# Will this change to a Trainium2 kernel pass its check?

The kernel runs 3 model parts in a row (vith, minicpm2, bitnet) on the 8 cores of one Trainium2 chip. It is written with Tile and Bass and kept as a source tree under src/, which a build step joins into one file. The check builds it, runs it in the instruction-level simulator with the race detector on, and compares the outputs with a reference. The source before the change passes.

## The change

~~~diff
--- a/src/bitnet/attention.py
+++ b/src/bitnet/attention.py
@@ -17,7 +17,8 @@
     nc.vector.tensor_copy(cols[:], ps)
     qk = k.bank("mm", (P, c.HEADS + KV, SEQ))
     nc.tensor.matmul(qk, lhsT=k.buf("b_rope")[:], rhs=cols[:, : c.HEADS + KV, :], start=True, stop=True)
-    nc.vector.tensor_copy(turned[:], qk)
+    nc.vector.tensor_scalar_mul(turned[:, : c.HEADS, :], qk[:, : c.HEADS, :], c.SCALE)
+    nc.scalar.copy(turned[:, c.HEADS :, :], qk[:, c.HEADS :, :])
 def grouped(v):
     return v.unsqueeze(2).broadcast_to([P, KV, GROUP, SEQ])
 def by_group(v):
@@ -29,54 +30,59 @@
     cols = k.bank("sc", (PAST, c.HEADS, SEQ))
     for at, heads, b in pairs():
         nc.tensor.matmul(cols[:, heads, b], lhsT=kT[:, at, :], rhs=q[:, heads, b], start=True, stop=True)
+    new = k.scratch((P, c.HEADS, SEQ), F32, "row32", 3)
+    nc.gpsimd.tensor_mul(by_group(new[:]), by_group(q), grouped(k.buf("b_turned")[:, c.HEADS :, :]))
     flat = k.scratch((PAST, c.HEADS, SEQ), F32, "row32", 3)
     nc.vector.tensor_copy(flat[:], cols)
-    new = k.scratch((P, c.HEADS, SEQ), F32, "row32", 3)
-    nc.gpsimd.tensor_mul(by_group(new[:]), by_group(q), grouped(k.buf("b_turned")[:, c.HEADS :, :]))
     rows = k.bank("sc", (HALF, 2, PAST + 1))
     flat, new = (t[:].rearrange("p h b -> p (h b)") for t in (flat, new))
-    for i in range(2):
-        here = slice(i * HALF, (i + 1) * HALF)
+    halves = [slice(i * HALF, (i + 1) * HALF) for i in range(2)]
+    for i, here in enumerate(halves):
+        nc.tensor.matmul(rows[:, i, PAST:], lhsT=new[:, here], rhs=k.buf("ones32")[:, :1], start=True, stop=True)
+    for i, here in enumerate(halves):
         nc.tensor.transpose(rows[:, i, :PAST], flat[:, here], k.buf("ident32")[:])
-        nc.tensor.matmul(rows[:, i, PAST:], lhsT=new[:, here], rhs=k.buf("ones32")[:, :1], start=True, stop=True)
     return rows
 def softmax(k, rows):
     nc = k.nc
     low = k.scratch((HALF, 2), F32, "b_low", 1)
-    nc.vector.tensor_reduce(low[:], rows, AX.X, ALU.max)
-    nc.vector.tensor_scalar_mul(low[:], low[:], -c.SCALE)
-    p = k.scratch((HALF, 2, PAST + 1), F32, "row32", 3)
-    total = k.scratch((HALF, 2), F32, "b_total", 1)
+    nc.vector.tensor_reduce(low[:], rows, AX.X, ALU.max, negate=True)
+    p = k.scratch((HALF, 2, PAST + 1), BF16, "p", 3)
+    inv = k.scratch((HALF, 2), F32, "b_total", 1)
     for i in range(2):
-        nc.scalar.activation(p[:, i, :], rows[:, i, :], ACT.Exp, bias=low[:, i : i + 1], scale=c.SCALE, accum_out=total[:, i : i + 1])
-    nc.vector.reciprocal(total[:], total[:])
-    nc.vector.tensor_mul(p[:], p[:], total[:].unsqueeze(2).broadcast_to([HALF, 2, PAST + 1]))
-    return p
-def mix(k, p):
+        nc.scalar.activation(p[:, i, :], rows[:, i, :], ACT.Exp, bias=low[:, i : i + 1], accum_out=inv[:, i : i + 1])
+    nc.vector.reciprocal(inv[:], inv[:])
+    return p, inv
+def spread(k, name, column, dtype):
+    nc = k.nc
+    ident, ones = (("ident32", "ones32") if dtype == F32 else ("ident", "ones"))
+    out = k.bank("mm", (P, 2, HALF))
+    for i in range(2):
+        diag = k.scratch((HALF, HALF), dtype, name, 2)
+        nc.scalar.mul(diag[:], k.buf(ident)[:HALF, :HALF], column[:, i : i + 1])
+        nc.tensor.matmul(out[:, i, :], lhsT=k.buf(ones)[:HALF, :], rhs=diag[:], start=True, stop=True)
+    return out.rearrange("p a b -> p (a b)").rearrange("p (h b) -> p h b", b=SEQ)
+def mix(k, p, inv):
     nc, v = k.nc, k.buf("b_vn")
-    half = k.scratch((HALF, 2, PAST), BF16, "p", 3)
-    nc.vector.tensor_copy(half[:], p[:, :, :PAST])
-    diag = k.scratch((HALF, 2, HALF), BF16, "p", 3)
     turned = k.bank("tr", (PAST, 2, HALF), BF16)
-    spread = k.bank("st", (P, 2, HALF))
     for i in range(2):
-        nc.tensor.transpose(turned[:, i, :], half[:, i, :], k.buf("ident")[:HALF, :HALF])
-        nc.gpsimd.tensor_scalar_mul(diag[:, i, :], k.buf("ident")[:HALF, :HALF], p[:, i, PAST:])
-        nc.tensor.matmul(spread[:, i, :], lhsT=k.buf("ones")[:HALF, :], rhs=diag[:, i, :], start=True, stop=True)
-    pT = k.scratch((PAST, c.HEADS, SEQ), BF16, "p", 3)
+        nc.tensor.transpose(turned[:, i, :], p[:, i, :PAST], k.buf("ident")[:HALF, :HALF])
+    pT = k.scratch((PAST, c.HEADS, SEQ), BF16, "pT", 3)
     nc.vector.tensor_copy(pT[:].rearrange("p h b -> p (h b)"), turned.rearrange("p a b -> p (a b)"))
-    new = k.scratch((P, c.HEADS, SEQ), F32, "row32", 3)
-    spread = spread.rearrange("p a b -> p (a b)").rearrange("p (h b) -> p h b", b=SEQ)
-    nc.vector.tensor_mul(by_group(new[:]), by_group(spread), grouped(k.buf("b_cols")[:, c.HEADS + KV :, :]))
     acc = k.bank("ac", (c.HD, c.HEADS, SEQ))
     for at, heads, b in pairs():
         nc.tensor.matmul(acc[:, heads, b], lhsT=v[:, at, :], rhs=pT[:, heads, b], start=True, stop=True)
-    nc.vector.tensor_add(k.buf("b_mix")[:], acc, new[:])
+    last = k.scratch((HALF, 2), F32, "b_last", 1)
+    nc.vector.tensor_copy(last[:], p[:, :, PAST])
+    new = k.scratch((P, c.HEADS, SEQ), F32, "row32", 3)
+    nc.vector.tensor_mul(by_group(new[:]), by_group(spread(k, "b_diag", last, BF16)), grouped(k.buf("b_cols")[:, c.HEADS + KV :, :]))
+    share = spread(k, "b_diag32", inv, F32)
+    nc.vector.tensor_add(new[:], acc, new[:])
+    nc.vector.tensor_mul(k.buf("b_mix")[:], new[:], share)
 def run(k, between):
     turn_heads(k)
     rows = scores(k)
     between()
-    mix(k, softmax(k, rows))
+    mix(k, *softmax(k, rows))
 def send(k):
     flat = k.buf("b_mix")[:].rearrange("p h b -> p (h b)")
     k.wire.send(gather(box(k, "A0", CORES, COLS), flat, "R p f -> S p R f"))
--- a/src/bitnet/ffn.py
+++ b/src/bitnet/ffn.py
@@ -1,7 +1,7 @@
 from src.bitnet.config import C as c
 from src.bitnet.config import FF_LAST, FF_OWN, Q_OWN
 from src.common import root
-from src.common.dims import CORES, F32
+from src.common.dims import ALU, CORES, F32
 from src.common.exchange import box, gather
 from src.common.matmul import accumulate
 def tiles():
@@ -17,10 +17,13 @@
             accumulate(nc, accs[-1][:n, f, :], [(k.buf(w)[:, m, at : at + n], h[:, m, :]) for m in range(c.TILES)])
     gate, rise = accs
     a = k.scratch((c.FF_P, c.FF_TILES, c.T), F32, "row32", 3)
+    b = k.scratch((c.FF_P, c.FF_TILES, c.T), F32, "row32", 3)
     for n, f in parts():
-        nc.vector.tensor_scalar_max(a[:n, f, :], gate[:n, f, :], 0.0)
+        r = k.buf("b_rms")[:n, :].unsqueeze(1).broadcast_to([n, f.stop - f.start, c.T])
+        nc.vector.scalar_tensor_tensor(a[:n, f, :], gate[:n, f, :], 0.0, r, ALU.max, ALU.mult)
         nc.scalar.square(a[:n, f, :], a[:n, f, :])
-        nc.vector.tensor_mul(hid[:n, f, :], a[:n, f, :], rise[:n, f, :])
+        nc.vector.tensor_mul(b[:n, f, :], rise[:n, f, :], r)
+        nc.vector.tensor_mul(hid[:n, f, :], a[:n, f, :], b[:n, f, :])
 def send(k):
     moves, every = [], box(k, "B1", CORES, c.FF_TILES, c.T)
     for n, f in parts():
--- a/src/bitnet/out_proj.py
+++ b/src/bitnet/out_proj.py
@@ -1,10 +1,11 @@
 from src.bitnet.config import C as c
 from src.bitnet.config import Q_OWN, SEQ
-from src.common.dims import ALU, AX, BF16, CORES, F32, P
+from src.common import norms
+from src.common.dims import ACT, ALU, AX, BF16, CORES, F32, P
 from src.common.exchange import SUMS, box, gather
 from src.common.matmul import accumulate
 def load_gain(k):
-    k.nc.sync.dma_start(out=k.buf("b_gm")[:], in_=k.ins["bitnet_g_m"].rearrange("(p k) -> p k", p=P))
+    k.nc.sync.dma_start(out=k.buf("b_gm")[:], in_=k.ins["bitnet_g_m"].partition_broadcast(c.T))
 def project(k):
     nc, mixT, x1 = k.nc, k.buf("b_mixT"), k.buf("b_x1")
     src = box(k, "A0", CORES, c.HEADS, SEQ).rearrange("p r h b -> p h r b")
@@ -15,26 +16,28 @@
     acc = k.bank("mm", (c.T, Q_OWN))
     accumulate(nc, acc, [(mixT[:, h, :], k.buf("b_wo")[:, h, :]) for h in range(c.HEADS)])
     nc.vector.tensor_add(x1[:], acc, box(k, "X", Q_OWN)[: c.T])
-    nc.scalar.copy(k.buf("b_x1h")[:], x1[:])
+    nc.vector.tensor_mul(k.buf("b_x1h")[:], x1[:], k.buf("b_gm")[:])
     sq = k.scratch((c.T, Q_OWN), F32, "row32", 3)
-    nc.vector.scalar_tensor_tensor(sq[:], x1[:], 1.0, x1[:], ALU.mult, ALU.mult, accum_out=k.buf("b_ssq")[:])
+    nc.scalar.activation(sq[:], x1[:], ACT.Square, accum_out=k.buf("b_ssq")[:])
 def send(k):
     rows = gather(box(k, "B0", CORES, Q_OWN)[: c.T], k.buf("b_x1h")[:], "R p n -> S p R n")
     sums = k.buf(f"box_{SUMS}")[: c.T, :].unsqueeze(2)
     k.wire.send(rows, gather(sums, k.buf("b_ssq")[:], "R p n -> S p R n"))
-def normalize(k):
-    nc, h2, h2T = k.nc, k.buf("b_h2"), k.buf("b_h2T")
-    r = k.scratch((c.T, 1), F32, "b_r", 1)
-    nc.vector.tensor_reduce(r[:], k.buf(f"box_{SUMS}")[: c.T, :], AX.X, ALU.add)
-    nc.vector.tensor_scalar(r[:], r[:], 1.0 / c.D, c.EPS, ALU.mult, ALU.add)
-    nc.gpsimd.tensor_tensor(r[:], r[:], k.buf("power")[: c.T, :1], ALU.pow)
-    x1 = box(k, "B0", c.D)[: c.T, :]
-    nc.vector.tensor_scalar_mul(h2[:], x1, r[:])
-    step = c.TILES // 2
-    for a in (0, step):
+def turn(k):
+    nc, rows, cols, step = k.nc, box(k, "B0", c.D)[: c.T, :], k.buf("b_h2T"), c.TILES // 4
+    for n, a in enumerate(range(0, c.TILES, step)):
         ps = k.bank("sc", (P, step, c.T), BF16)
         for i in range(step):
-            nc.tensor.transpose(ps[:, i, :], h2[:, a + i :: c.TILES], k.buf("ident")[: c.T, : c.T])
-        gain = k.buf("b_gm")[:, a : a + step].unsqueeze(2).broadcast_to([P, step, c.T])
-        nc.vector.tensor_mul(h2T[:, a : a + step, :], ps, gain)
+            nc.tensor.transpose(ps[:, i, :], rows[:, a + i :: c.TILES], k.buf("ident")[: c.T, : c.T])
+        k.copy(cols[:, a : a + step, :], ps)
+def inverse_rms(k):
+    nc = k.nc
+    total = k.scratch((c.T, 1), F32, "b_r", 1)
+    nc.vector.tensor_reduce(total[:], k.buf(f"box_{SUMS}")[: c.T, :], AX.X, ALU.add)
+    r = norms.inverse_root(k, total[:], c.D, c.EPS)
+    diag = k.scratch((c.T, c.T), F32, "b_diag32", 2)
+    nc.vector.tensor_scalar_mul(diag[:], k.buf("ident32")[: c.T, : c.T], r)
+    out = k.bank("st", (P, c.T))
+    nc.tensor.matmul(out, lhsT=k.buf("ones32")[: c.T, :], rhs=diag[:], start=True, stop=True)
+    nc.scalar.copy(k.buf("b_rms")[:], out)
 
--- a/src/bitnet/plan.py
+++ b/src/bitnet/plan.py
@@ -5,6 +5,7 @@
 ALL = ("core_a", "core_b", "hbm")
 SHARDS = {f"bitnet_{n}": (None, ALL) for n in ("w_q", "w_k", "w_v", "w_o", "w_gate", "w_up", "w_down")}
 SHARDS |= {f"bitnet_{n}": (ALL, None, None, None) for n in ("k_past", "v_past")}
+SHARDS["bitnet_g_m"] = (ALL,)
 VECTORS = [("bitnet_g_a", c.TILES, P)]
 LOADS = [
     Load("b_wqkv", "bitnet_w_q", cols=(0, Q_OWN)),
@@ -24,7 +25,8 @@
     a.buf("b_wu", (P, c.TILES, FF_OWN), BF16, "m_ffnB2", "b_ffn", over="m_wgu")
     a.buf("b_wd", (c.FF_P, CORES, c.FF_TILES, Q_OWN), BF16, "m_ffnB", "end")
     a.buf("b_rope", (P, P), BF16, "start", "b_attn")
-    a.buf("b_gm", (P, c.TILES), BF16, "start", "b_ffn")
+    a.buf("b_gm", (c.T, Q_OWN), BF16, "start", "b_out")
+    a.buf("b_rms", (P, c.T), F32, "b_out", "b_ffn")
     a.buf("b_cs_row", (2, P), BF16, "start", "v_attn")
     a.buf("b_cs", (P, 2), F32, "start", "v_attn")
     a.buf("b_h", (P, c.TILES, OWN), BF16, "m_ffnB", "b_qkv")
@@ -37,7 +39,6 @@
     a.buf("b_x1", (c.T, Q_OWN), F32, "b_out", "end")
     a.buf("b_x1h", (c.T, Q_OWN), BF16, "b_out", "b_ffn")
     a.buf("b_ssq", (c.T, 1), F32, "b_out", "b_ffn")
-    a.buf("b_h2", (c.T, c.D), BF16, "b_out", "b_ffn")
     a.buf("b_h2T", (P, c.TILES, c.T), BF16, "b_out", "b_ffn")
     a.buf("b_hid", (c.FF_P, c.FF_TILES, c.T), BF16, "b_ffn", "end")
     a.buf("b_y2", (c.T, Q_OWN), BF16, "end", "end")
--- a/src/schedule.py
+++ b/src/schedule.py
@@ -86,7 +86,7 @@
     keys = b_cache.turn_keys(k)
     run(weave(v_ffn.run(k, A), *spread(keys, 3, times=7), (1, call(m_plan.load_out, k, stream, 0), 0)))
     first = chain(call(v_handover.finish, k, A), call(m_plan.load_out, k, stream, 1), m_norm_in.run(k, A))
-    run(weave(v_ffn.run(k, B), *spread(keys, 1, times=8), *spread(first, 6, times=2, count=2), *spread(first, 8)))
+    run(weave(v_ffn.run(k, B), *spread(keys, 1, times=8), (6, first, 0)))
     qkv = chain(m_qkv.heads(k, A), call(v_handover.finish, k, B))
     run(weave(qkv, (1, call(m_plan.load_hidden, k, stream), 0)))
     run(weave(m_attention.run(k, A), *spread(m_norm_in.run(k, B), 1), (3, v_handover.rows(k, A), 0)))
@@ -99,7 +99,7 @@
     ffn = [(2, chain(m_out_proj.project(k, B), call(b_cache.load_values, k, stream)), 0), *spread(second, 3)]
     run(weave(m_ffn.run(k, A), *ffn, (11, call(stream.issue, b_plan.LOADS[3:4], True), 0)))
     first = chain(call(m_handover.finish, k, A), b_norm_in.run(k))
-    ffn = [*spread(first, 6, times=4), (6, call(stream.issue, b_plan.LOADS[4:5], True), 0)]
+    ffn = [(6, first, 0), (6, call(stream.issue, b_plan.LOADS[4:5], True), 0)]
     ffn += [(8, m_handover.turn_rows(k, A), 0), (9, call(b_norm_in.send_rows, k), 0)]
     ffn += [(11, chain(call(b_norm_in.in_order, k), call(b_qkv.run, k), call(b_qkv.send, k)), 0)]
     late = chain(call(b_plan.load_down, k, stream), call(stream.issue, b_plan.LOADS[5:], True))
@@ -114,7 +114,8 @@
     b_out_proj.project(k)
     b_out_proj.send(k)
     keep_warm(k, 16)
-    b_out_proj.normalize(k)
+    b_out_proj.turn(k)
+    b_out_proj.inverse_rms(k)
     m_handover.send_rows(k, B)
     b_ffn.up(k)
     b_ffn.send(k)
~~~

## Review

The change rewrites the bitnet attention, output projection and feed-forward of the kernel and alters two weaves in src/schedule.py. Which files does src/ hold, so that the memory planner, the bank allocator and the scratch pools can be found?

~~~text
$ wc -l src/*
    1 src/NAME
   82 src/bitnet/attention.py
   21 src/bitnet/cache.py
   13 src/bitnet/config.py
   40 src/bitnet/ffn.py
   23 src/bitnet/norm_in.py
   39 src/bitnet/out_proj.py
   49 src/bitnet/plan.py
   23 src/bitnet/qkv.py
   22 src/bitnet/rope.py
  206 src/build.py
   68 src/common/arena.py
   28 src/common/banks.py
   20 src/common/consts.py
   14 src/common/dims.py
   18 src/common/down.py
   54 src/common/exchange.py
   28 src/common/groups.py
   20 src/common/kernel.py
   19 src/common/layer.py
   11 src/common/matmul.py
   52 src/common/norms.py
    4 src/common/order.py
    9 src/common/output.py
   21 src/common/residual.py
   26 src/common/root.py
   63 src/common/softmax.py
   52 src/common/stream.py
   20 src/common/transpose.py
   32 src/common/vectors.py
   29 src/common/weave.py
   30 src/main.py
   22 src/minicpm2/attention.py
    4 src/minicpm2/config.py
   25 src/minicpm2/ffn.py
   14 src/minicpm2/handover.py
    8 src/minicpm2/norm_in.py
   11 src/minicpm2/out_proj.py
   50 src/minicpm2/plan.py
   31 src/minicpm2/qkv.py
   40 src/minicpm2/rope.py
  124 src/schedule.py
   23 src/vith/attention.py
    2 src/vith/config.py
   19 src/vith/ffn.py
   19 src/vith/handover.py
   57 src/vith/norm_in.py
   13 src/vith/out_proj.py
   54 src/vith/plan.py
   28 src/vith/qkv.py
 1681 total
~~~

The listing shows src/common/arena.py (68 lines), src/common/banks.py and src/common/norms.py, which likely hold the memory rules. How does src/common/arena.py place buffers, and how does it decide which of them may share bytes?

~~~text
$ cat -n src/common/arena.py | sed -n '1,68p'
1	import random
2	from dataclasses import dataclass
3	from src.common.dims import P, size
4	LIMIT = 189 * 1024
5	GRAIN = 64
6	ORDERS = 200
7	@dataclass
8	class Buffer:
9	    name: str
10	    shape: tuple
11	    dtype: object
12	    first: int
13	    last: int
14	    over: str = ""
15	    offset: int = -1
16	    held: int = -1
17	    @property
18	    def bytes(self):
19	        n = size(self.dtype)
20	        for d in self.shape[1:]:
21	            n *= d
22	        return -(-n // GRAIN) * GRAIN
23	    def meets(self, other):
24	        return self.first <= max(other.last, other.held) and other.first <= max(self.last, self.held)
25	def fit(order):
26	    done, offsets = [], {}
27	    for b in order:
28	        at = 0
29	        for o in sorted((o for o in done if o.meets(b)), key=lambda o: offsets[o.name]):
30	            if offsets[o.name] - at >= b.bytes:
31	                break
32	            at = max(at, offsets[o.name] + o.bytes)
33	        offsets[b.name] = at
34	        done.append(b)
35	    return offsets
36	class Arena:
37	    def __init__(self, stages):
38	        self.at = {s: i for i, s in enumerate(stages)}
39	        self.buffers, self.tiles, self.pool = {}, {}, None
40	    def buf(self, name, shape, dtype, first, last, over=""):
41	        assert name not in self.buffers and shape[0] <= P, name
42	        b = self.buffers[name] = Buffer(name, tuple(shape), dtype, self.at[first], self.at[last], over)
43	        if over:
44	            base = self.buffers[over]
45	            assert base.last < b.first and b.bytes <= base.bytes, name
46	            base.held = b.last
47	    def solve(self):
48	        rng, best = random.Random(1), None
49	        for n in range(ORDERS):
50	            noise = {b.name: 1 + (0.6 * rng.random() if n else 0) for b in self.buffers.values()}
51	            order = sorted((b for b in self.buffers.values() if not b.over), key=lambda b: (-b.bytes * noise[b.name], b.first, b.name))
52	            offsets = fit(order)
53	            peak = max(offsets[b.name] + b.bytes for b in order)
54	            if best is None or peak < best[0]:
55	                best = (peak, offsets)
56	            if peak <= LIMIT:
57	                break
58	        self.peak = best[0]
59	        assert self.peak <= LIMIT, f"SBUF plan needs {self.peak} bytes"
60	        for b in self.buffers.values():
61	            b.offset = best[1][b.over or b.name]
62	    def open(self, pool):
63	        self.pool = pool
64	    def tile(self, name):
65	        if name not in self.tiles:
66	            b = self.buffers[name]
67	            self.tiles[name] = self.pool.tile(list(b.shape), b.dtype, name=name, tag=name, offset=b.offset)
68	        return self.tiles[name]
~~~

The listing also gives src/common/banks.py with 28 lines, where PSUM banks are likely handed out. How many banks does each of the names mm, sc, tr, st and ac rotate over, and how are views typed?

~~~text
$ cat -n src/common/banks.py | sed -n '1,28p'
1	from concourse import bass
2	from src.common.dims import BANK_F32, F32, P
3	RINGS = {
4	    "mm": 2,
5	    "sc": 3,
6	    "tr": 1,
7	    "ac": 1,
8	    "st": 1,
9	}
10	assert sum(RINGS.values()) == 8
11	class Banks:
12	    def __init__(self, tc, stack):
13	        self.pools = {
14	            name: stack.enter_context(tc.tile_pool(name=f"psum_{name}", bufs=n, space=bass.MemoryType.PSUM))
15	            for name, n in RINGS.items()
16	        }
17	    def take(self, ring, shape, dtype=F32):
18	        cols = 1
19	        for d in shape[1:]:
20	            cols *= d
21	        wide = BANK_F32 if dtype == F32 else 2 * BANK_F32
22	        assert cols <= wide, shape
23	        v = self.pools[ring].tile([P, wide], dtype, name=ring, tag=ring)[: shape[0], :cols]
24	        if len(shape) == 3:
25	            v = v.rearrange("p (a b) -> p a b", a=shape[1])
26	        elif len(shape) == 4:
27	            v = v.rearrange("p (a b c) -> p a b c", a=shape[1], b=shape[2])
28	        return v
~~~

The listing also gives src/common/norms.py with 52 lines; the change calls norms.inverse_root from src/bitnet/out_proj.py. Does that function exist with the signature (k, total, width, eps), and what does it return?

~~~text
$ cat -n src/common/norms.py | sed -n '1,52p'
1	from src.common.dims import ALU, AX, BF16, F32, P
2	from src.common.matmul import accumulate
3	def over_tokens(v, tokens):
4	    return v.unsqueeze(2).broadcast_to([v.shape[0], v.shape[1], tokens])
5	def over_tiles(v, n):
6	    return v.unsqueeze(1).broadcast_to([v.shape[0], n, v.shape[1]])
7	def inverse_root(k, sums, features, eps):
8	    n = sums.shape[0]
9	    v = k.scratch((P, 1), F32, "norm_v", 2)
10	    k.nc.vector.tensor_scalar(v[:n], sums, 1.0 / features, eps, ALU.mult, ALU.add)
11	    r = k.scratch((P, 1), F32, "norm_r", 2)
12	    k.nc.gpsimd.tensor_tensor(r[:n], v[:n], k.buf("power")[:n, :1], ALU.pow)
13	    return r[:n]
14	def spread(k, column):
15	    n = column.shape[0]
16	    diag = k.scratch((P, 32), F32, "norm_diag", 2)
17	    k.nc.vector.tensor_scalar_mul(diag[:n, :n], k.buf("ident32")[:n, :n], column)
18	    yield
19	    out = k.bank("st", (P, n))
20	    k.nc.tensor.matmul(out, lhsT=k.buf("ones32")[:n, :], rhs=diag[:n, :n], start=True, stop=True)
21	    return out
22	def sum_squares(k, sq):
23	    out = k.bank("st", (sq.shape[2], 1))
24	    accumulate(k.nc, out, [(sq[:, i, :], k.buf("ones")[:, :1]) for i in range(sq.shape[1])])
25	    return out
26	def scale_rows(k, sq, features, eps):
27	    yield
28	    r = inverse_root(k, sum_squares(k, sq), features, eps)
29	    return (yield from spread(k, r))
30	def layer_norm(k, out, x, gain, bias, eps):
31	    nc, n, tokens = k.nc, x.shape[1], x.shape[2]
32	    part = k.scratch((P, tokens), F32, "norm_part", 2)
33	    nc.vector.tensor_reduce(part[:], x.rearrange("p m t -> p t m"), AX.X, ALU.add)
34	    yield
35	    sums = k.bank("st", (P, tokens))
36	    nc.tensor.matmul(sums, lhsT=k.buf("ones32")[:], rhs=part[:], start=True, stop=True)
37	    c = k.scratch((P, n, tokens), F32, "norm_c", 2)
38	    nc.vector.scalar_tensor_tensor(c[:], over_tiles(sums, n), -1.0 / (n * P), x, ALU.mult, ALU.add)
39	    sq = k.scratch((P, n, tokens), BF16, "norm_sq", 2)
40	    nc.scalar.square(sq[:], c[:])
41	    nc.vector.tensor_mul(c[:], c[:], over_tokens(gain, tokens))
42	    r = yield from scale_rows(k, sq[:], n * P, eps)
43	    nc.vector.tensor_mul(c[:], c[:], over_tiles(r, n))
44	    nc.vector.tensor_add(out, c[:], over_tokens(bias, tokens))
45	def rms_norm(k, out, x, gain, eps):
46	    nc, n, tokens = k.nc, x.shape[1], x.shape[2]
47	    sq = k.scratch((P, n, tokens), BF16, "norm_sq", 2)
48	    nc.scalar.square(sq[:], x)
49	    c = k.scratch((P, n, tokens), F32, "norm_c", 2)
50	    nc.vector.tensor_mul(c[:], x, over_tokens(gain, tokens))
51	    r = yield from scale_rows(k, sq[:], n * P, eps)
52	    nc.vector.tensor_mul(out, c[:], over_tiles(r, n))
~~~

The arena asserts a 189 KiB peak, the rings are mm 2, sc 3, tr 1, ac 1, st 1, and norms.inverse_root fits the new call. The change resizes b_gm, adds b_rms and drops b_h2 in src/bitnet/plan.py. Which buffers stand there with which stage spans, and which loads?

~~~text
$ cat -n src/bitnet/plan.py | sed -n '1,49p'
1	from src.bitnet.config import C as c
2	from src.bitnet.config import FF_LAST, FF_OWN, KV, KV_OWN, PAIRS, PAST, Q_OWN, SEQ
3	from src.common.dims import BF16, CORES, F32, OWN, P
4	from src.common.stream import Load
5	ALL = ("core_a", "core_b", "hbm")
6	SHARDS = {f"bitnet_{n}": (None, ALL) for n in ("w_q", "w_k", "w_v", "w_o", "w_gate", "w_up", "w_down")}
7	SHARDS |= {f"bitnet_{n}": (ALL, None, None, None) for n in ("k_past", "v_past")}
8	VECTORS = [("bitnet_g_a", c.TILES, P)]
9	LOADS = [
10	    Load("b_wqkv", "bitnet_w_q", cols=(0, Q_OWN)),
11	    Load("b_wqkv", "bitnet_w_k", cols=(Q_OWN, Q_OWN + KV_OWN)),
12	    Load("b_wqkv", "bitnet_w_v", cols=(Q_OWN + KV_OWN, Q_OWN + 2 * KV_OWN)),
13	    Load("b_wo", "bitnet_w_o"),
14	    Load("b_wg", "bitnet_w_gate", "(p k) n -> p k n"),
15	    Load("b_wu", "bitnet_w_up", "(p k) n -> p k n"),
16	]
17	def plan(a):
18	    a.buf("b_kn", (P, PAIRS // 4, 4, c.HD), BF16, "v_attn", "v_ffnB")
19	    a.buf("b_kT", (P, PAIRS, PAST), BF16, "v_ffnA", "b_attn")
20	    a.buf("b_vn", (PAST, PAIRS, c.HD), BF16, "m_ffnA", "b_attn")
21	    a.buf("b_wqkv", (P, c.TILES, Q_OWN + 2 * KV_OWN), BF16, "m_qkvB", "b_qkv")
22	    a.buf("b_wo", (P, c.TILES, Q_OWN), BF16, "m_ffnA2", "b_out")
23	    a.buf("b_wg", (P, c.TILES, FF_OWN), BF16, "m_ffnA2", "b_ffn")
24	    a.buf("b_wu", (P, c.TILES, FF_OWN), BF16, "m_ffnB2", "b_ffn", over="m_wgu")
25	    a.buf("b_wd", (c.FF_P, CORES, c.FF_TILES, Q_OWN), BF16, "m_ffnB", "end")
26	    a.buf("b_rope", (P, P), BF16, "start", "b_attn")
27	    a.buf("b_gm", (P, c.TILES), BF16, "start", "b_ffn")
28	    a.buf("b_cs_row", (2, P), BF16, "start", "v_attn")
29	    a.buf("b_cs", (P, 2), F32, "start", "v_attn")
30	    a.buf("b_h", (P, c.TILES, OWN), BF16, "m_ffnB", "b_qkv")
31	    a.buf("b_hT", (P, c.TILES, c.T), BF16, "m_ffnB", "b_qkv")
32	    a.buf("b_qkv", (c.T, Q_OWN + 2 * KV_OWN), BF16, "m_ffnB", "b_attn")
33	    a.buf("b_cols", (P, c.HEADS + 2 * KV, SEQ), BF16, "b_attn", "b_attn")
34	    a.buf("b_turned", (P, c.HEADS + KV, SEQ), BF16, "b_attn", "b_attn")
35	    a.buf("b_mix", (P, c.HEADS, SEQ), BF16, "b_attn", "b_out")
36	    a.buf("b_mixT", (P, c.HEADS, c.T), BF16, "b_out", "b_out")
37	    a.buf("b_x1", (c.T, Q_OWN), F32, "b_out", "end")
38	    a.buf("b_x1h", (c.T, Q_OWN), BF16, "b_out", "b_ffn")
39	    a.buf("b_ssq", (c.T, 1), F32, "b_out", "b_ffn")
40	    a.buf("b_h2", (c.T, c.D), BF16, "b_out", "b_ffn")
41	    a.buf("b_h2T", (P, c.TILES, c.T), BF16, "b_out", "b_ffn")
42	    a.buf("b_hid", (c.FF_P, c.FF_TILES, c.T), BF16, "b_ffn", "end")
43	    a.buf("b_y2", (c.T, Q_OWN), BF16, "end", "end")
44	def load_down(k, stream):
45	    tile, full = k.buf("b_wd"), c.FF_P * (c.FF_TILES - 1)
46	    rows = k.ins["bitnet_w_down"].rearrange("(r l) n -> r l n", r=CORES)
47	    copies = [(tile[:, :, f, :], rows[:, f * c.FF_P : (f + 1) * c.FF_P, :].rearrange("r p n -> p r n")) for f in range(c.FF_TILES - 1)]
48	    copies.append((tile[:FF_LAST, :, c.FF_TILES - 1, :], rows[:, full:, :].rearrange("r p n -> p r n")))
49	    stream.fill(tile, copies, k.latest)
~~~

The changed weaves replace spread(first, 6, ...) by a single (6, first, 0) entry. How does src/common/weave.py interpret the triple of offset, generator and count, and when is a generator drained?

~~~text
$ cat -n src/common/weave.py | sed -n '1,29p'
1	def run(*stages):
2	    for s in stages:
3	        for _ in s:
4	            pass
5	def chain(*stages):
6	    for s in stages:
7	        yield from s
8	def call(f, *args):
9	    f(*args)
10	    yield
11	def limit(steps, n):
12	    for _ in range(n):
13	        if next(steps, "end") == "end":
14	            return
15	        yield
16	def weave(main, *script):
17	    at = {}
18	    for n, steps, count in script:
19	        at.setdefault(n, []).append((steps, count))
20	    n = 0
21	    for n, _ in enumerate(main, 1):
22	        for steps, count in at.pop(n, ()):
23	            yield from limit(steps, count or 10**6)
24	        yield
25	    for n in sorted(at):
26	        for steps, count in at[n]:
27	            yield from limit(steps, count or 10**6)
28	def spread(steps, first, every=1, times=100, count=1):
29	    return [(first + i * every, steps, count) for i in range(times)]
~~~

The changed turn reads box B0 on the tensor engine before the sums are read. How does src/common/exchange.py place the boxes, signal arrival and make a reader wait for it?

~~~text
$ cat -n src/common/exchange.py | sed -n '1,54p'
1	from dataclasses import dataclass
2	from src.common.dims import BF16, F32, P, WORLD
3	BOXES = {
4	    "A0": (P, 3072),
5	    "A1": (P, 3840),
6	    "B0": (P, 3072),
7	    "B1": (P, 3072),
8	    "X": (P, 320),
9	}
10	SUMS = "sums"
11	def plan(arena, first, last):
12	    for name, (p, cols) in BOXES.items():
13	        arena.buf(f"box_{name}", (p, cols), BF16, first, last)
14	    arena.buf(f"box_{SUMS}", (P, 8), F32, first, last)
15	@dataclass
16	class Move:
17	    out: object
18	    src: object
19	    how: dict
20	def gather(out, src, pattern):
21	    return Move(out, src, dict(repeat=pattern))
22	def scatter(out, src, pattern):
23	    return Move(out, src, dict(rearrange=pattern))
24	class Wire:
25	    def __init__(self, k, stack, sends, dram):
26	        self.dram = {name: k.nc.dram_tensor(name, list(shape), BF16) for name, shape in dram.items()}
27	        boxes = [k.buf(f"box_{name}")[:] for name in (*BOXES, SUMS)]
28	        whole = [t[tuple(slice(None) for _ in t.shape)] for t in self.dram.values()]
29	        self.cc = stack.enter_context(k.tc.collective(replica_groups=WORLD, shared_outs=[*boxes, *whole], sems=sends))
30	        self.sems = list(self.cc.sems)
31	    def take(self):
32	        return self.sems.pop(0)
33	    def send(self, *moves):
34	        sem, total = self.take(), 0
35	        for m in moves:
36	            total += self.cc.remote_dma_broadcast_einops(m.out, m.src, remote_sem=sem, **m.how)
37	        self.cc.wait_inc(sem, total, acquire=[m.out for m in moves])
38	def box(k, name, *dims):
39	    n, letters = 1, "abcd"[: len(dims)]
40	    for d in dims:
41	        n *= d
42	    v = k.buf(f"box_{name}")[:, :n]
43	    if len(dims) == 1:
44	        return v
45	    sizes = dict(zip(letters[:-1], dims))
46	    return v.rearrange(f"p ({' '.join(letters)}) -> p {' '.join(letters)}", **sizes)
47	def gather_tiles(k, out, src):
48	    flat = src.rearrange("p m t -> p (m t)")
49	    k.wire.send(gather(out.rearrange("p r m t -> p r (m t)"), flat, "R p f -> S p R f"))
50	def scatter_tiles(k, out, src):
51	    flat = lambda t: t.rearrange("p r m t -> p r (m t)")
52	    k.wire.send(scatter(flat(out), flat(src), "R p S f -> S p R f"))
53	def scatter_mix(k, out, src):
54	    k.wire.send(scatter(out, src, "R (S j) t n -> S (t j) R n"))
~~~

weave gives (6, first, 0) an unbounded drain at step 6 of the main generator, box() is a plain view and Wire.send waits with an acquire list. The change takes scratch under the tags p, pT, b_diag, b_diag32 and b_last. Which scratch tags with which shapes and buffer counts stand in src/ before the change?

~~~text
$ grep -rnE 'scratch\(|k\.small|small\.tile' src
src/minicpm2/rope.py:21:        four = k.scratch((P, CHUNKS, 4, TURNED), BF16, "pT", 3)
src/minicpm2/rope.py:34:    a = k.scratch((P, 2, g.tokens), F32, "row32", 3)
src/minicpm2/rope.py:37:    b = k.scratch((P, 2, g.tokens), F32, "row32", 3)
src/minicpm2/ffn.py:17:        t = k.scratch((P, g.tokens), F32, "p", 3)[: c.FF_P, :]
src/minicpm2/qkv.py:14:    raw = k.scratch((P, 2, g.tokens), BF16, "pT", 3)
src/minicpm2/qkv.py:25:    cols = k.scratch((c.HD, g.tokens), BF16, "pT", 3)
src/common/softmax.py:13:    it.low = k.scratch((P, 1), F32, "sm_low", 4)
src/common/softmax.py:16:    it.p = k.scratch((P, 512), BF16, "p", 3)
src/common/softmax.py:22:    it.pT = k.scratch((P, 4, P), BF16, "pT", 3)
src/common/softmax.py:52:            self.totals = self.k.scratch((P, self.heads), F32, "sm_total", 3)
src/common/softmax.py:61:            inv = self.k.scratch((P, self.heads), F32, "sm_inv", 2)
src/common/norms.py:9:    v = k.scratch((P, 1), F32, "norm_v", 2)
src/common/norms.py:11:    r = k.scratch((P, 1), F32, "norm_r", 2)
src/common/norms.py:16:    diag = k.scratch((P, 32), F32, "norm_diag", 2)
src/common/norms.py:32:    part = k.scratch((P, tokens), F32, "norm_part", 2)
src/common/norms.py:37:    c = k.scratch((P, n, tokens), F32, "norm_c", 2)
src/common/norms.py:39:    sq = k.scratch((P, n, tokens), BF16, "norm_sq", 2)
src/common/norms.py:47:    sq = k.scratch((P, n, tokens), BF16, "norm_sq", 2)
src/common/norms.py:49:    c = k.scratch((P, n, tokens), F32, "norm_c", 2)
src/common/kernel.py:13:    def scratch(self, shape, dtype, tag, bufs):
src/common/kernel.py:14:        return self.small.tile(list(shape), dtype, name=tag, tag=tag, bufs=bufs)
src/vith/norm_in.py:26:    stats = k.scratch((P, n, 6), F32, "ln_stats", 2)
src/vith/norm_in.py:29:    mv = k.scratch((P, 2), F32, "ln_mv", 2)
src/vith/norm_in.py:31:    r = k.scratch((P, 1), F32, "ln_r", 4)
src/vith/norm_in.py:34:    low = k.scratch((P, 1), F32, "ln_low", 4)
src/vith/norm_in.py:54:    rows = k.scratch((P, c.TILES, g.mine), BF16, "pT", 3)
src/bitnet/norm_in.py:8:    x, h = k.scratch((P, c.TILES, OWN), BF16, "pT", 3), k.buf("b_h")[:]
src/bitnet/rope.py:17:    other = k.scratch((P, P), BF16, "pT", 3)
src/bitnet/attention.py:32:    flat = k.scratch((PAST, c.HEADS, SEQ), F32, "row32", 3)
src/bitnet/attention.py:34:    new = k.scratch((P, c.HEADS, SEQ), F32, "row32", 3)
src/bitnet/attention.py:45:    low = k.scratch((HALF, 2), F32, "b_low", 1)
src/bitnet/attention.py:48:    p = k.scratch((HALF, 2, PAST + 1), F32, "row32", 3)
src/bitnet/attention.py:49:    total = k.scratch((HALF, 2), F32, "b_total", 1)
src/bitnet/attention.py:57:    half = k.scratch((HALF, 2, PAST), BF16, "p", 3)
src/bitnet/attention.py:59:    diag = k.scratch((HALF, 2, HALF), BF16, "p", 3)
src/bitnet/attention.py:66:    pT = k.scratch((PAST, c.HEADS, SEQ), BF16, "p", 3)
src/bitnet/attention.py:68:    new = k.scratch((P, c.HEADS, SEQ), F32, "row32", 3)
src/bitnet/ffn.py:19:    a = k.scratch((c.FF_P, c.FF_TILES, c.T), F32, "row32", 3)
src/bitnet/out_proj.py:19:    sq = k.scratch((c.T, Q_OWN), F32, "row32", 3)
src/bitnet/out_proj.py:27:    r = k.scratch((c.T, 1), F32, "b_r", 1)
~~~

Scratch tags pT, p and row32 already exist with 3 slots each, while b_diag, b_diag32 and b_last are new. Next the numbers: which values has src/bitnet/config.py for T, D, HEADS, SEQ, PAST and FF_P?

~~~text
$ cat -n src/bitnet/config.py | sed -n '1,13p'
1	from src.common.dims import CORES
2	from src.common.layer import Layer
3	C = Layer("bitnet", T=96, D=2560, HEADS=20, HD=128, FF_P=128, FF_TILES=4, EPS=1e-6, SCALE=0.088388348)
4	IN_TILES = 12
5	KV = 5
6	GROUP = C.HEADS // KV
7	SEQ = C.T // CORES
8	PAST = 128
9	PAIRS = SEQ * KV
10	Q_OWN, KV_OWN = C.D // CORES, KV * C.HD // CORES
11	FF_OWN = 3456 // CORES
12	FF_LAST = FF_OWN - 3 * C.FF_P
13	SENDERS = C.T // 16
~~~

The bitnet sizes are T 96 and Q_OWN 320. The generators of the second weave decide what is live when the moved chain runs. What stands in src/bitnet/norm_in.py: yields, and lines with their engines?

~~~text
$ grep -rnE . src/bitnet/norm_in.py
1:from src.bitnet.config import C as c
2:from src.bitnet.config import IN_TILES as n
3:from src.bitnet.config import Q_OWN, SENDERS
4:from src.common import norms, vectors
5:from src.common.dims import BF16, CORES, OWN, P
6:from src.common.exchange import box, gather_tiles, scatter
7:def run(k):
8:    x, h = k.scratch((P, c.TILES, OWN), BF16, "pT", 3), k.buf("b_h")[:]
9:    y = k.buf("m_yA")[:, :, :OWN]
10:    k.nc.vector.tensor_copy(x[:, :n, :], y)
11:    k.nc.vector.tensor_copy(x[:, n:, :], y[:, : c.TILES - n, :])
12:    yield from norms.rms_norm(k, h, x[:], vectors.cols(k, "bitnet_g_a"), c.EPS)
13:    gather_tiles(k, box(k, "A0", CORES, c.TILES, OWN), h)
14:def send_rows(k):
15:    rows, d = k.buf("m_rowsA")[:OWN, :], n * P
16:    k.nc.gpsimd.tensor_copy(rows[:, d:], rows[:, : c.D - d])
17:    k.wire.send(scatter(box(k, "X", Q_OWN), rows, "R j (S n) -> S (R j) n"))
18:def in_order(k):
19:    src = box(k, "A0", CORES, c.TILES, OWN)[:, :SENDERS, :, :].rearrange("p r m j -> p m r j")
20:    out = k.buf("b_hT")[:].rearrange("p m (r j) -> p m r j", j=OWN)
21:    half = c.TILES // 2
22:    k.nc.vector.tensor_copy(out[:, :half], src[:, :half])
23:    k.nc.scalar.copy(out[:, half:], src[:, half:])
~~~

b_norm_in.run with finish before it has four resumptions, matching the four old weave entries. Next the byte limit: the LIMIT of the arena is 193536 bytes, and b_gm grows from 64 to 640. How many SBUF bytes per partition do docs/ give to the arena and small pools together?

~~~text
$ grep -rnE '(192|20[0-9](\.[0-9]+)?) ?(\*|KiB|KB|K|k)|19660[0-9]|21[0-9]{4}|bytes (per|a|each) partition|per[- ]partition' docs
(library or docs, not printed)
~~~

docs/trainium-docs/memories/01-sbuf.md line 288 gives about 207.87 KiB as usable, and 02-tile.md line 48 says that, where tiles placed by offset overlap, the first write of a tile waits for the last use of the tiles written before it on those bytes. What exact ceiling and reserve does the size table in docs/trainium-docs/memories/01-sbuf.md give for the arena plus small pools?

~~~text
$ cat -n docs/trainium-docs/memories/01-sbuf.md | sed -n '276,296p'
(library or docs, not printed)
~~~

For trn2 the size table gives 224 KiB less 16 KiB less 129 bytes, so 212863 bytes for both pools. The open point is memory: arena.py lines 46 to 59 may settle anywhere up to 193536, and the packing it finds was not computed. Does the changed kernel build and match?

## Verdict

1. The change folds the scale into q, defers the softmax division, moves the gain before the gather and applies the inverse root in the feed-forward. Algebraically this agrees with the lines the diff removes.
2. Arrival: turn reads B0 on the tensor engine first. exchange.py line 37 acquires rows and sums together, so both reads are covered.
3. Weaves: weave.py 21-29 drains the chain at step 6. b_norm_in.run plus finish makes four resumptions, as before, and norms.py keeps its order.
4. Banks: spread takes the two mm banks of banks.py line 4, each read before the next reuse; st is taken once by inverse_rms.
5. Spans: b_rms and b_gm cover their uses. By 02-tile.md line 48, the first write of a tile placed by offset waits for the last use of the tiles written before it on its bytes.
6. Weightiest risk, open: memory. b_gm grows from 64 to 640 bytes, and the new b_diag, b_diag32 and b_last slots enlarge the small pool. The arena may reach 193536 of 212863 bytes; the packing was not computed. It likely still fits.
7. Interfaces: norms.inverse_root fits the new call (norms.py line 7). The kernel likely passes.

Forecast: passes.

## The check

~~~text
tile_stack_vith_minicpm2_bitnet.py: 48 modules, 1538 lines
Relative error of output 0 in the simulator: 3.507e-03
Relative error of output 1 in the simulator: 3.947e-03
Relative error of output 2 in the simulator: 6.505e-03
1 passed
~~~

## What the pass rests on

The run passed with output errors 3.507e-03, 3.947e-03 and 6.505e-03, so the packing held. One order to test next is the acquire of B0 in Wire.send. Where does lib/concourse/tile.py define wait_inc and its acquire argument?

~~~text
$ grep -rnE 'def wait_inc|acquire' lib/concourse/tile.py
(library or docs, not printed)
~~~

A patch that drops only the B0 rows from the acquire must tell the two moves of one send apart. Which calls of k.wire.send stand in src/, and how many moves does each pass?

~~~text
$ grep -rnE 'wire\.send\(|self\.cc\.wait_inc|cc\.wait_inc|moves' src
src/common/root.py:9:def send(k, moves, own=True):
src/common/root.py:13:            for out_of, src in moves:
src/common/root.py:19:            total = sum(bin(get_cc_xor_peer_info(r, r).peer_dma_mask).count("1") for r in range(1, CORES)) * len(moves)
src/common/root.py:20:            cc.wait_inc(sem, total, acquire=[out_of(r) for r in range(1, CORES) for out_of, _ in moves])
src/common/root.py:21:            for out_of, src in moves if own else ():
src/common/exchange.py:33:    def send(self, *moves):
src/common/exchange.py:35:        for m in moves:
src/common/exchange.py:37:        self.cc.wait_inc(sem, total, acquire=[m.out for m in moves])
src/common/exchange.py:49:    k.wire.send(gather(out.rearrange("p r m t -> p r (m t)"), flat, "R p f -> S p R f"))
src/common/exchange.py:52:    k.wire.send(scatter(flat(out), flat(src), "R p S f -> S p R f"))
src/common/exchange.py:54:    k.wire.send(scatter(out, src, "R (S j) t n -> S (t j) R n"))
src/bitnet/norm_in.py:17:    k.wire.send(scatter(box(k, "X", Q_OWN), rows, "R j (S n) -> S (R j) n"))
src/bitnet/attention.py:88:    k.wire.send(gather(box(k, "A0", CORES, COLS), flat, "R p f -> S p R f"))
src/bitnet/ffn.py:28:    moves, every = [], box(k, "B1", CORES, c.FF_TILES, c.T)
src/bitnet/ffn.py:32:        moves.append(gather(out, flat(k.buf("b_hid")[:n, f, :]), "R p f -> S p R f"))
src/bitnet/ffn.py:33:    k.wire.send(*moves)
src/bitnet/out_proj.py:25:    k.wire.send(rows, gather(sums, k.buf("b_ssq")[:], "R p n -> S p R n"))
src/bitnet/qkv.py:18:    moves, at = [], 0
src/bitnet/qkv.py:21:        moves.append(scatter(out, k.buf("b_qkv")[:, at : at + n], "R (S b) n -> S b R n"))
src/bitnet/qkv.py:23:    k.wire.send(*moves)
~~~

tile.py defines wait_inc at line 727, and src/bitnet/out_proj.py line 25, ffn.py line 33 and qkv.py line 23 pass several moves. What does the docstring of wait_inc, lines 727 to 800, say becomes ordered beyond the acquired buffers?

~~~text
$ cat -n lib/concourse/tile.py | sed -n '727,803p'
(library or docs, not printed)
~~~

The docstring says that, for a buffer in acquire which the peers wrote, the reads and writes that this core makes of it later wait for the arrivals, and src/bitnet/out_proj.py line 25 passes rows and the F32 sums. What does the check report when the acquire of that send names the sums without the rows?

The acquire in src/common/exchange.py line 37 makes the transposes of turn wait until the peers have written box B0. Before the change the first read of B0 after this send came on the vector engine behind the sums, which arrive on the same semaphore; now the tensor engine reads B0 first and uses no value of the sums. With B0 left out of the acquire, likely nothing orders these transposes after the remote writes, so the kernel should fail with a data race on box B0.

~~~diff
--- a/src/common/exchange.py
+++ b/src/common/exchange.py
@@ -34,7 +34,7 @@
         sem, total = self.take(), 0
         for m in moves:
             total += self.cc.remote_dma_broadcast_einops(m.out, m.src, remote_sem=sem, **m.how)
-        self.cc.wait_inc(sem, total, acquire=[m.out for m in moves])
+        self.cc.wait_inc(sem, total, acquire=[m.out for m in moves if m.out.dtype == F32] or [m.out for m in moves])
 def box(k, name, *dims):
     n, letters = 1, "abcd"[: len(dims)]
     for d in dims:
~~~

The build succeeds, and the race detector likely stops the run with a RaceCondition between a peer's remote write into box_B0 and a tensor-engine transpose of turn that reads it.

~~~text
tile_stack_vith_minicpm2_bitnet.py: 48 modules, 1538 lines
E   concourse.bass_interp.WorkerRaceCondition: Worker process crashed during simulation: 1 (exit code 1), 2 (exit code 1), 3 (exit code 1), 4 (exit code 1), 5 (exit code 1), 6 (exit code 1), 7 (exit code 1), 8 (exit code 1)
E   Worker 1 raised bass_rust.RaceCondition: Multi-core race on box_B0_662: prior op issued by core 0, current op issued by core 0 (detected on core 0)
E   READ(box_B0_662) without proper synchronization with prior op WRITE(box_B0_662) that updates collective_21_88 to 2, but this READ only waited on collective_21_88 >= 0.
E   Prior Instruction I-4284 :  PL RemoteDMABroadcastHostgenTriggerAnt wait:S[DVE_88]>=231 out=[dt.bfloat16@box_B0_662_set:[[3072, 96], [1, 2560]]] in=[dt.bfloat16@b_x1h_4279_set:[[320, 96], [1, 320]]] contiguous_bytes=640 remote_sem=135 remote_sem_name=collective_21_88 local_sem_update=SyncUpdate(sync_type='semaphore', id=159, ant_name='DMAHOSTGEN3_88', update_mode='sem-add-imm', update_value=16, update_reg=None) src_stride_d=0 src_stride_i=262144 src_stride_j=0 dst_stride_s=640 dst_stride_i=262144 dst_stride_j=0 dim_i=96 dim_j=1 dst_shared=False cce=0 cce_dtype=0 replica_group_size=8 port_peer_only=False  layer=timed_kernel
E   Current Instruction I-7544 :  PE Ldweights wait:S[DMAHOSTGEN3_88]>=112 in=[dt.bfloat16@box_B0_662_set:[[3072, 96], [20, 128]]] is_transpose=True tile_size=(128, 128) tile_position=(0, 0)  layer=timed_kernel
E   Prior WRITE AP: PhysicalAccessPattern(ap=[[3072, 96], [1, 320]], offset=0, dtype=dt.bfloat16, dynamic_ap_info=None, memref='box_B0_662', memsetref='box_B0_662_set', shape_register=None, bass_ap=None)
E   Current READ AP: PhysicalAccessPattern(ap=[[3072, 96], [20, 128]], offset=0, dtype=dt.bfloat16, dynamic_ap_info=None, memref='box_B0_662', memsetref='box_B0_662_set', shape_register=None, bass_ap=None)
E   Shadow view of prior WRITE:2500
E   Shadow view of current READ:2502
E   Prior Instruction Traceback:
E     File "test_sim_stack_vith_minicpm2_bitnet.py", line 1161, in test_tile_stack_vith_minicpm2_bitnet
E       _rtest()
E     File "test_sim_stack_vith_minicpm2_bitnet.py", line 867, in test_tile_stack_vith_minicpm2_bitnet
E       _ret = tile_stack_vith_minicpm2_bitnet_kernel(tc, ins, outs)
E     File "src/main.py:30, in tile_stack_vith_minicpm2_bitnet_kernel
E       schedule__program(common_kernel__Kernel(tc, ins, outs, arena, banks, small), stack)
E     File "src/schedule.py:45, in schedule__program
E       schedule__bitnet(k)
E     File "src/schedule.py:115, in schedule__bitnet
E       bitnet_out_proj__send(k)
E     File "src/bitnet/out_proj.py:25, in bitnet_out_proj__send
E       k.wire.send(rows, common_exchange__gather(sums, k.buf("b_ssq")[:], "R p n -> S p R n"))
E     File "src/common/exchange.py:36, in send
E       total += self.cc.remote_dma_broadcast_einops(m.out, m.src, remote_sem=sem, **m.how)
E     File "concourse/tile.py", line 989, in remote_dma_broadcast_einops
E     File "concourse/bass.py", line 830, in remote_dma_broadcast_einops
E   Current Instruction Traceback:
E     File "test_sim_stack_vith_minicpm2_bitnet.py", line 1161, in test_tile_stack_vith_minicpm2_bitnet
E       _rtest()
E     File "test_sim_stack_vith_minicpm2_bitnet.py", line 867, in test_tile_stack_vith_minicpm2_bitnet
E       _ret = tile_stack_vith_minicpm2_bitnet_kernel(tc, ins, outs)
E     File "src/main.py:30, in tile_stack_vith_minicpm2_bitnet_kernel
E       schedule__program(common_kernel__Kernel(tc, ins, outs, arena, banks, small), stack)
E     File "src/schedule.py:45, in schedule__program
E       schedule__bitnet(k)
E     File "src/schedule.py:117, in schedule__bitnet
E       bitnet_out_proj__turn(k)
E     File "src/bitnet/out_proj.py:31, in bitnet_out_proj__turn
E       nc.tensor.transpose(ps[:, i, :], rows[:, a + i :: bitnet_config__C.TILES], k.buf("ident")[: bitnet_config__C.T, : bitnet_config__C.T])
E   caused by RuntimeError: in instruction I-7544: OpDebugInfo(OpDebugInfoData { op_name: None, tensorizer_id: None, filename: Some("tile_stack_vith_minicpm2_bitnet.py"), lineno: Some(710), bass_funcname: Some("bitnet_out_proj__turn"), kernel_name: Some("test_tile_stack_vith_minicpm2_bitnet:timed_kernel"), 
E   (The other workers' errors are in this exception's `raised`, and on stderr.)
1 failed
~~~

## Why

In src/common/exchange.py, line 37, the acquire for the send of src/bitnet/out_proj.py names both box_B0 and the sums, and the changed kernel passed with turn transposing box_B0 ahead of the reduction of the sums. With that acquire cut to the sums, the run ended in a RaceCondition on box_B0: the PE read in turn had waited on collective_21_88 >= 0, while the prior write updates it to 2. In the printed message that write is a broadcast issued by core 0 itself, not by a peer as forecast. The runs do not isolate the changed weaves, the bank rings or the SBUF packing.

To carry away: in these runs the reads of box_B0 held where the acquire of its send named it, and raced where that acquire named the sums alone.

Read before the verdict: src/common/arena.py:1-68, src/common/banks.py:1-28, src/common/norms.py:1-52, src/bitnet/plan.py:1-49, src/common/weave.py:1-29, src/common/exchange.py:1-54, src/bitnet/config.py:1-13, docs/trainium-docs/memories/01-sbuf.md:276-296.
